# Will this change to a Trainium2 kernel pass its check?

The kernel runs 3 model parts in a row (pythia1b, helium, granmoe) on the 8 cores of one Trainium2 chip. It is written with Tile and Bass and kept as a source tree under src/, which a build step joins into one file. The check builds it, runs it in the instruction-level simulator with the race detector on, and compares the outputs with a reference. The source before the change passes.

## The change

~~~diff
--- a/src/granmoe/project.py
+++ b/src/granmoe/project.py
@@ -1,19 +1,23 @@
 from src.common.exchange import arrival
 from src.common.kit import ALU
 from src.common.norms import inverse_root
-from src.common.shapes import CORES, P
+from src.common.shapes import CORES, HALF, P
 from src.granmoe.config import PAIRS, PAST, SEQS, TILES, WIDTH
 def by_group(ap):
     return ap.rearrange("p g (r a) -> p r a g", a=2)
 def clear(k):
     k.pool.memset(k.a["g_x"], 0.0)
     k.cleared = k.settle("pool", k.pool.memset(k.a["g_mix"], 0.0))
+def keep_residual(k):
+    for j in range(2):
+        k.kept = k.done("pool", k.pool.tensor_copy(k.a["y_last"][:, j], k.a[f"recv_y{j}"][:, 0:4, HALF - SEQS :]))
 def inputs(k, bank):
     k.bank(bank)
+    k.hold(k.pe, k.kept)
     out = k.a.f32(bank, P, TILES * SEQS)
     for j in range(2):
         lane = out.rearrange("p (i j t) -> p j i t", i=4, j=2)[:, j]
-        k.pe.matmul(lane, k.a["ident"], k.a[f"recv_y{j}"][:, 0:4, 168:192], start=j == 0, stop=False, skip_group_check=True)
+        k.pe.matmul(lane, k.a["ident"], k.a["y_last"][:, j], start=j == 0, stop=False, skip_group_check=True)
     k.hold(k.pe, arrival(k, "x"))
     for r in range(CORES):
         last = k.pe.matmul(out, k.a["ident"], k.a["recv_x"][:, r, :], start=False, stop=r == CORES - 1, skip_group_check=True)
--- a/src/helium/plan.py
+++ b/src/helium/plan.py
@@ -17,7 +17,8 @@
     ("send_x", "const", 5632, (P, 192), BF16, "hdown", "decode"),
     ("recv_h0", "act", 27648, (P, 8, HALF), BF16, "hdown", "decode"),
     ("recv_h1", "act", 30720, (P, 8, HALF), BF16, "hdown", "decode"),
-    ("recv_x", "w1", 22528, (P, 8, 192), BF16, "hdown", "decode"),
+    ("recv_x", "act", 6144, (P, 8, 192), BF16, "hdown", "decode"),
+    ("y_last", "const", 6016, (P, 2, 4, 24), BF16, "gate_up", "decode"),
     ("own_h", "act", 14336, (P, 2, HALF), BF16, "decode", "decode"),
     ("piece_h", "w1", 25600, (96, 2, OWN), BF16, "decode", "decode"),
     ("rows_h0", "w1", 0, (96, 2048), BF16, "hdown", "final"),
--- a/src/pythia1b/plan.py
+++ b/src/pythia1b/plan.py
@@ -26,8 +26,8 @@
     ("send_b", "act", 21504, (P, TILES, HALF), BF16, "down_b", "down_a"),
     ("recv_b0", "act", 27648, (P, 8, HALF), BF16, "front", "down_a"),
     ("recv_b1", "act", 30720, (P, 8, HALF), BF16, "front", "down_a"),
-    ("recv_y0", "act", 6144, (P, 8, HALF), BF16, "down_b", "decode"),
-    ("recv_y1", "act", 9216, (P, 8, HALF), BF16, "down_b", "decode"),
+    ("recv_y0", "act", 6144, (P, 8, HALF), BF16, "down_b", "gate_up"),
+    ("recv_y1", "act", 9216, (P, 8, HALF), BF16, "down_b", "gate_up"),
     ("send_early", "w1", 56832, (P, TILES, EARLY), BF16, "down_b", "hdown"),
     ("recv_early", "act", 16896, (P, 8, 2 * EARLY), BF16, "down_b", "hdown"),
     ("send_late", "w1", 26624, (P, TILES, LATE), BF16, "hdown", "decode"),
--- a/src/schedule.py
+++ b/src/schedule.py
@@ -60,19 +60,20 @@
     k.stream.feed(rest, arrival(k, "y1"), sent(k, "y1"), k.keys_read)
     second.down_early(k, range(0, 16, 2))
     second.send_early(k)
+    project.keep_residual(k)
     prepare.load_library(k)
     h_body.squares(k, 0)
     h_body.squares(k, 1)
 def layer_two(k):
     h_body.inputs(k)
+    exchange.signal(k, "read", k.kept, *k.squared, k.h_in_ready[1, 7])
     h_body.gate_and_up(k)
     exchange.signal(k, "gated", k.gate_up_done)
     prepare.clear_parts(k)
     h_body.down_first(k)
-    gated = arrival(k, "gated")
+    exchange.gather(k, "x", k.a["send_x"], k.a["recv_x"], k.shared, arrival(k, "read"))
     jobs = [row_transfer(k.a["piece_b"][:, n, :], k.a["rows_b"][:, n]) for n in range(2)]
-    exchange.to_root(k, [exchange.Job("rows_b", jobs, (*k.pieces_b, gated))])
-    exchange.gather(k, "x", k.a["send_x"], k.a["recv_x"], k.shared, gated)
+    exchange.to_root(k, [exchange.Job("rows_b", jobs, (*k.pieces_b, arrival(k, "gated")))])
     h_body.early_rows(k)
     take(h_body.down_lane(k, 0))
     h_body.send_lane(k, 0)
~~~

## Review

The change moves recv_x into the act region, adds y_last, and makes gather x await the arrival of a new read signal instead of gated. This look is to find out in what order src/schedule.py runs the phases and where the gated signal stands.

~~~text
$ cat -n src/schedule.py | sed -n '1,80p'
1	from src.common import consts, exchange, store, vectors
2	from src.common.exchange import arrival, row_transfer, sent
3	from src.common.kit import take
4	from src.granmoe import body as g_body
5	from src.granmoe import finish as g_finish
6	from src.granmoe import load as g_load
7	from src.granmoe import prepare
8	from src.granmoe import project
9	from src.helium import body as h_body
10	from src.helium import load as h_load
11	from src.pythia1b import load, prompt, second
12	def run(k):
13	    with k.open("constants", ends=("pool",)):
14	        consts.emit(k)
15	        prepare.constants(k)
16	    with k.open("stack") as section:
17	        layer_one(k)
18	        layer_two(k)
19	        layer_three(k)
20	        section.finish("x w_v w_q w_k h_a h_m", k.up_done)
21	        section.finish("w_gate h_up_lo h_up_hi", k.gate_up_done)
22	        store.rows_landed(k, section, "rows_b", sent(k, "part_h1"))
23	        section.finish("rows_early", k.piece_early)
24	        section.finish("rows_h0 rows_h1", k.own_rows)
25	    store.prompt_b(k)
26	    stored(k, "rows_early", store.prompt_early)
27	    stored(k, "rows_h0", store.helium_0)
28	    stored(k, "rows_h1", store.helium_1)
29	    stored(k, "rows_late", store.prompt_late)
30	    with k.open("final"):
31	        g_finish.fold(k, 1)
32	        exchange.all_sent(k)
33	    store.decoded(k)
34	def stored(k, rows, out):
35	    with k.open(rows) as section:
36	        store.rows_landed(k, section, rows)
37	    out(k)
38	def layer_one(k):
39	    for sp_half, act_half in zip(load.prompt(k, 0), load.prompt(k, 1)):
40	        k.stream.load(k.sp, *sp_half)
41	        k.stream.load(k.act, *act_half)
42	    vectors.load_gains(k)
43	    vectors.load_small(k)
44	    k.stream.feed(load.projections(k) + load.up(k) + load.out(k))
45	    vectors.load_own(k)
46	    k.stream.feed(g_load.projections(k) + g_load.past(k, "k_past", "k_past"))
47	    prompt.front(k)
48	    prompt.projections(k)
49	    k.stream.feed(h_load.gate(k) + h_load.up_low(k), k.k_filled)
50	    prompt.attention_and_up(k)
51	    k.hold(k.pool, k.softmax_done)
52	    project.clear(k)
53	    second.up_first_half(k)
54	    k.stream.feed(h_load.up_high(k), k.up_done)
55	    second.down_second_half(k)
56	    second.turn_keys(k)
57	    k.folded_b = [second.gather_half_b(k, lane) for lane in range(2)][-1]
58	    prepare.repeat_keys(k)
59	    rest = h_load.down(k) + g_load.past(k, "v_past", "v_stage") + g_load.output(k)
60	    k.stream.feed(rest, arrival(k, "y1"), sent(k, "y1"), k.keys_read)
61	    second.down_early(k, range(0, 16, 2))
62	    second.send_early(k)
63	    prepare.load_library(k)
64	    h_body.squares(k, 0)
65	    h_body.squares(k, 1)
66	def layer_two(k):
67	    h_body.inputs(k)
68	    h_body.gate_and_up(k)
69	    exchange.signal(k, "gated", k.gate_up_done)
70	    prepare.clear_parts(k)
71	    h_body.down_first(k)
72	    gated = arrival(k, "gated")
73	    jobs = [row_transfer(k.a["piece_b"][:, n, :], k.a["rows_b"][:, n]) for n in range(2)]
74	    exchange.to_root(k, [exchange.Job("rows_b", jobs, (*k.pieces_b, gated))])
75	    exchange.gather(k, "x", k.a["send_x"], k.a["recv_x"], k.shared, gated)
76	    h_body.early_rows(k)
77	    take(h_body.down_lane(k, 0))
78	    h_body.send_lane(k, 0)
79	    exchange.to_root(k, [exchange.Job("rows_early", [row_transfer(k.a["piece_early"], k.a["rows_early"])], (k.piece_early,))])
80	    prepare.sort_values(k)
~~~

That look showed layer_one ending with prepare.load_library and h_body.squares, and layer_two gathering x under the gated arrival. This look is to find out what h_body.inputs, squares and gate_and_up call and whether k.h_in_ready is set there.

~~~text
$ cat -n src/helium/body.py | sed -n '1,80p'
1	from src.common import exchange
2	from src.common.exchange import arrival, sent
3	from src.common.fold import to_rows
4	from src.common.shapes import EARLY
5	from src.helium import down, gate_up, norm
6	from src.pythia1b import finish
7	DOWN_BANKS = (0, 1, 2, 3)
8	def squares(k, lane):
9	    norm.squares(k, lane, sent(k, "part_b0"), sent(k, "part_b1"))
10	def inputs(k):
11	    k.h_in_ready = {}
12	    for lane in range(2):
13	        norm.scale_input(k, lane)
14	    norm.add_squares(k)
15	def gate_and_up(k):
16	    k.joined, k.gated = [None] * 7, [None] * 7
17	    k.act.preload_act_table_set("natural_log_exp_and_others")
18	    filled = gate_up.together(k, (0, 1, 2))
19	    norm.root(k, 1)
20	    k.act.preload_act_table_set("silu_and_others")
21	    gate_up.scale(k, 0, filled)
22	    gate_up.scale(k, 1, filled)
23	    for f in range(4):
24	        gate_up.join(k, f)
25	        if f == 0:
26	            halves = [(slice(96 * n, 96 * n + 96), k.a["piece_b"][:, n, :]) for n in range(2)]
27	            k.pieces_b = to_rows(k, k.a["own_b"], halves, 7, ("dve", "dve"), k.folded_b)
28	        gate_up.scale(k, f + 2, filled if f == 0 else gate_up.single(k, f + 2))
29	    gate_up.join(k, 4)
30	    gate_up.join(k, 5)
31	    gate_up.scale(k, 6, gate_up.single(k, 6))
32	    gate_up.join(k, 6)
33	    k.gate_up_done = k.now("pe")
34	def down_first(k):
35	    for d in range(3):
36	        down.product(k, d, DOWN_BANKS[d], range(6))
37	    opened = finish.residual(k, "early", 4)
38	    for d in range(8):
39	        bank = DOWN_BANKS[d % 4]
40	        down.keep_part(k, d, bank, down.product(k, d, bank, range(6, 7) if d < 3 else range(7)), "act")
41	    k.folded_early = finish.fold_early(k, 4, opened)
42	def down_lane(k, lane):
43	    for n, d in enumerate(range(8 + lane, 16, 2)):
44	        bank = DOWN_BANKS[n % 4]
45	        down.keep_part(k, d, bank, down.product(k, d, bank, range(7)), "dve" if n % 2 else "act")
46	        yield
47	def send_lane(k, lane):
48	    send = exchange.lane_of(k.a["send_h"], lane)
49	    exchange.scatter(k, f"part_h{lane}", send, k.a[f"recv_h{lane}"], k.now("act"), k.now("dve"), arrival(k, "gated"))
50	def early_rows(k):
51	    (k.piece_early,) = to_rows(k, k.a["own_early"], [(slice(0, EARLY), k.a["piece_early"])], 5, ("act",), k.folded_early)
~~~

The schedule look showed where signals and gathers stand, not how they work. This look is to find out how signal, arrival, gather and to_root in src/common/exchange.py count their semaphores and which engine queue they use.

~~~text
$ cat -n src/common/exchange.py | sed -n '1,80p'
1	from typing import NamedTuple
2	from concourse.libnrt import PhysicalAddress
3	from concourse.replica_groups import get_dma_mask_from_physical, logical_to_physical_core_id
4	from src.common.order import Mark
5	from src.common.shapes import CORES, OWN
6	NODE_CORES, ALL_ENGINES = 128, 16
7	class Port:
8	    def __init__(self, k, name):
9	        self.arrived, self.sent = (k.tc.alloc_semaphore(f"{kind}_{name}") for kind in ("arrived", "sent"))
10	        self.total, self.own = 0, k.pool.remote_dma_broadcast_local_sem_inc
11	def _open(k, name, after):
12	    port = k.ports[name] = Port(k, name)
13	    k.hold(k.pool, *after)
14	    return port
15	def _send(k, name, out, in_, after, **pattern):
16	    port = _open(k, name, after)
17	    inst = k.pool.remote_dma_broadcast_einops(out, in_, port.arrived, port.sent, **pattern)
18	    port.total = inst.ins.remote_sem_inc()
19	class Job(NamedTuple):
20	    name: str
21	    transfers: list
22	    after: tuple
23	    from_root: bool = True
24	def to_root(k, jobs):
25	    ports = [Port(k, job.name) for job in jobs]
26	    for port, job in zip(ports, jobs):
27	        senders = range(0 if job.from_root else 1, CORES)
28	        port.total, port.own = sum(_engines(r) for r in senders) * len(job.transfers), ALL_ENGINES * len(job.transfers)
29	        k.ports[job.name] = port
30	    for arm in k.pool.switch_core_id(n=NODE_CORES):
31	        rank = arm.logical % CORES
32	        root = PhysicalAddress.from_phys(logical_to_physical_core_id(arm.logical - rank))
33	        mask = get_dma_mask_from_physical(arm.pa.phys, root.phys)
34	        assert mask.bit_count() == _engines(rank)
35	        for port, job in zip(ports, jobs):
36	            for mark in job.after:
37	                k.pool.wait_ge(mark.sem, mark.value)
38	            sent = 0
39	            if rank or job.from_root:
40	                for to, source in job.transfers:
41	                    k.pool.remote_dma(to(rank), source, port.arrived, port.sent, root.pnc, root.rid, mask)
42	                    sent += _engines(rank)
43	            if rank:
44	                k.pool.sem_inc(port.arrived, port.total)
45	            if sent < port.own:
46	                k.pool.sem_inc(port.sent, port.own - sent)
47	def all_sent(k):
48	    for name in k.ports:
49	        k.hold(k.pool, sent(k, name))
50	def _engines(rank):
51	    return ALL_ENGINES if rank < CORES // 2 else 8
52	def arrival(k, name):
53	    return Mark(k.ports[name].arrived, k.ports[name].total, None)
54	def sent(k, name):
55	    return Mark(k.ports[name].sent, k.ports[name].own, None)
56	def signal(k, name, *after):
57	    port = _open(k, name, after)
58	    inst = k.pool.remote_sem_update_broadcast(port.arrived, port.sent)
59	    port.total = inst.ins.remote_sem_inc()
60	def scatter(k, name, send, recv, *after):
61	    _send(k, name, recv, send, after, rearrange="R p S t -> S p R t")
62	def lane_of(ap, lane):
63	    return ap.rearrange("p (i j) t -> p j i t", j=2)[:, lane]
64	def both_lanes(ap):
65	    return ap.rearrange("p (i j) t -> p i (j t)", j=2)
66	def gather(k, name, mine, every, *after):
67	    _send(k, name, every, mine, after, repeat="R p f -> S p R f")
68	def row_transfer(piece, rows):
69	    return lambda rank: rows[:, rank * OWN : (rank + 1) * OWN], piece
~~~

The schedule look showed sections named constants, stack and final, not the memory plan. This look is to find out which tiles of src/pythia1b/plan.py lie in the act and const regions and over which phases.

~~~text
$ cat -n src/pythia1b/plan.py | sed -n '1,80p'
1	from src.common.arena import BF16, F32
2	from src.common.shapes import EARLY, HALF, LATE, OWN, P, T, TILES
3	BUFFERS = [
4	    ("x", "w1", 0, (P, 3, 2048), BF16, "front", "front"),
5	    ("w_v", "w1", 12288, (P, 2, 2048), BF16, "front", "qk"),
6	    ("w_q", "w1", 20480, (P, 2, 2048), BF16, "front", "qk"),
7	    ("w_k", "w1", 28672, (P, 2, 2048), BF16, "front", "qk"),
8	    ("h_a", "w1", 36864, (P, TILES, T), BF16, "front", "qk"),
9	    ("h_m", "w1", 49280, (P, TILES, T), BF16, "front", "up"),
10	    ("w_up", "w2", 0, (P, 2, 8192), BF16, "front", "up"),
11	    ("w_o", "w3", 0, (P, 2, 2048), BF16, "front", "decode"),
12	    ("w_down", "w3", 8192, (P, 8, 2048), BF16, "front", "decode"),
13	    ("hid_b", "act", 0, (P, 8, HALF), BF16, "attend", "down_b"),
14	    ("hid_a", "act", 3072, (P, 8, HALF), BF16, "up", "decode"),
15	    ("q_t", "act", 6144, (P, 2, T), BF16, "qk", "attend"),
16	    ("k_t", "act", 7680, (P, 2, T), BF16, "qk", "attend"),
17	    ("trig_raw", "act", 9216, (48, 2, 8, 32), BF16, "front", "front"),
18	    ("junk", "act", 12288, (P, 2048), BF16, "front", "front"),
19	    ("v_r", "act", 13824, (P, 3, OWN), BF16, "qk", "attend"),
20	    ("probs", "act", 11520, (P, 3, T), BF16, "attend", "attend"),
21	    ("probs_t", "act", 9216, (P, 3, T), BF16, "attend", "attend"),
22	    ("mix_t", "act", 15360, (P, 2, T), BF16, "attend", "decode"),
23	    ("rope_tab", "act", 16896, (64, 2, T), BF16, "front", "attend"),
24	    ("rope_tmp", "act", 18432, (64, 2, T), F32, "attend", "attend"),
25	    ("x_own", "act", 66176, (P, 3, OWN), BF16, "front", "decode"),
26	    ("send_b", "act", 21504, (P, TILES, HALF), BF16, "down_b", "down_a"),
27	    ("recv_b0", "act", 27648, (P, 8, HALF), BF16, "front", "down_a"),
28	    ("recv_b1", "act", 30720, (P, 8, HALF), BF16, "front", "down_a"),
29	    ("recv_y0", "act", 6144, (P, 8, HALF), BF16, "down_b", "decode"),
30	    ("recv_y1", "act", 9216, (P, 8, HALF), BF16, "down_b", "decode"),
31	    ("send_early", "w1", 56832, (P, TILES, EARLY), BF16, "down_b", "hdown"),
32	    ("recv_early", "act", 16896, (P, 8, 2 * EARLY), BF16, "down_b", "hdown"),
33	    ("send_late", "w1", 26624, (P, TILES, LATE), BF16, "hdown", "decode"),
34	    ("recv_late", "w1", 42496, (P, 8, 2 * LATE), BF16, "hdown", "decode"),
35	    ("own_b", "const", 4096, (P, 2, HALF), BF16, "down_b", "decode"),
36	    ("own_early", "const", 4864, (P, 2, EARLY), BF16, "hdown", "decode"),
37	    ("fold_tmp", "act", 12288, (P, 2, 2 * EARLY), F32, "down_b", "decode"),
38	    ("piece_b", "act", 67712, (96, 2, OWN), BF16, "gate_up", "hdown"),
39	    ("piece_early", "w1", 37376, (P, OWN), BF16, "hdown", "decode"),
40	    ("piece_late", "w1", 37888, (LATE, OWN), BF16, "decode", "decode"),
41	    ("rows_b", "w1", 14336, (96, 2, 2048), BF16, "hdown", "final"),
42	    ("rows_early", "w1", 28672, (P, 2048), BF16, "hdown", "final"),
43	    ("rows_late", "w1", 32768, (LATE, 2048), BF16, "hdown", "final"),
44	    ("gains", "const", 0, (P, 88), F32, "front", "final"),
45	    ("rows_ln", "const", 4096, (8, 1024), BF16, "front", "front"),
46	    ("rows_rms", "const", 6144, (12, OWN), BF16, "front", "front"),
47	    ("rows_qk", "const", 352, (2, OWN), BF16, "front", "front"),
48	    ("rows_up", "act", 18432, (1, 1024), BF16, "front", "front"),
49	    ("rows_out", "act", 68736, (3, OWN), BF16, "front", "decode"),
50	    ("pick_biases", "act", 69248, (3, P), BF16, "front", "decode"),
51	    ("bias", "const", 928, (P, 20), F32, "front", "final"),
52	    ("stats", "const", 1024, (P, 2, 4, 6), F32, "front", "front"),
53	    ("moments", "const", 1312, (P, 2, 2), F32, "front", "front"),
54	    ("norm_scale", "const", 1344, (P, 3), F32, "front", "front"),
55	    ("act_sums", "const", 1376, (P, 4), F32, "front", "front"),
56	    ("row_max", "const", 1408, (P, 3, 2), F32, "front", "down_a"),
57	    ("row_sum", "const", 1440, (P, 3, 2), F32, "front", "down_a"),
58	]
59	GAIN_A, BIAS_A, GAIN_M, BIAS_M, GAIN_H, GAIN_G = 0, 16, 32, 48, 64, 80
60	B_Q, B_K, B_V, B_O, B_DOWN, B_UP, B_OUT = 0, 2, 4, 6, 8, 10, 18
~~~

Hazards so far: recv_x now takes act bytes from 6144 that recv_y0 names too, so late readers of recv_y0 on other cores matter, y_last needs free const bytes at 6016, and the read signal must cover each reader. This look is to find out who reads recv_y, recv_x, y_last or send_x in src.

~~~text
$ grep -rnE 'recv_y|recv_x|y_last|send_x|arrival\(k, .y|k\.shared|"x"' src
src/schedule.py:60:    k.stream.feed(rest, arrival(k, "y1"), sent(k, "y1"), k.keys_read)
src/schedule.py:75:    exchange.gather(k, "x", k.a["send_x"], k.a["recv_x"], k.shared, gated)
src/pythia1b/norm.py:5:    x, root = k.a["x"][:, n, :], k.a["norm_scale"][:, n : n + 1]
src/pythia1b/norm.py:11:    x, stats, moments, sums = k.a["x"], k.a["stats"], k.a["moments"], k.a["act_sums"]
src/pythia1b/spread.py:13:    x = k.a["x"][:, n, :].rearrange("p (i q j) -> p i j q", i=2, j=LANES)
src/pythia1b/plan.py:4:    ("x", "w1", 0, (P, 3, 2048), BF16, "front", "front"),
src/pythia1b/plan.py:29:    ("recv_y0", "act", 6144, (P, 8, HALF), BF16, "down_b", "decode"),
src/pythia1b/plan.py:30:    ("recv_y1", "act", 9216, (P, 8, HALF), BF16, "down_b", "decode"),
src/pythia1b/load.py:6:    return [(f"x{n}_{part}", k.a["x"][:, n, cols], x[:, n, cols]) for n in range(3)]
src/pythia1b/second.py:33:    exchange.gather(k, f"y{lane}", k.a["own_b"][:, lane, :], k.a[f"recv_y{lane}"], folded, arrival(k, f"part_b{lane}"))
src/pythia1b/second.py:39:    exchange.scatter(k, "part_early", both_lanes(k.a["send_early"]), k.a["recv_early"], k.now("act"), arrival(k, "y1"))
src/granmoe/project.py:16:        k.pe.matmul(lane, k.a["ident"], k.a[f"recv_y{j}"][:, 0:4, 168:192], start=j == 0, stop=False, skip_group_check=True)
src/granmoe/project.py:17:    k.hold(k.pe, arrival(k, "x"))
src/granmoe/project.py:19:        last = k.pe.matmul(out, k.a["ident"], k.a["recv_x"][:, r, :], start=False, stop=r == CORES - 1, skip_group_check=True)
src/helium/down.py:20:        k.shared = k.done(name, copy(k.a["send_x"][:, 24 * d : 24 * d + 24], out[:, FIRST:]))
src/helium/norm.py:10:        y, gain = k.a[f"recv_y{lane}"][:, i, :], k.a["gains"][:, GAIN_H + 2 * i + lane : GAIN_H + 2 * i + lane + 1]
src/helium/norm.py:14:    k.squared += (k.done("act", k.act.activation(k.a["h_sq"][:, lane], k.a[f"recv_y{lane}"], ACT.Square)),)
src/helium/plan.py:17:    ("send_x", "const", 5632, (P, 192), BF16, "hdown", "decode"),
src/helium/plan.py:20:    ("recv_x", "w1", 22528, (P, 8, 192), BF16, "hdown", "decode"),
~~~

The grep pointed to src/helium/norm.py lines 10 and 14 as readers of recv_y. This look is to find out which engines run these reads, what marks they set in k.squared and k.h_in_ready, and whether index [1, 7] is the last of the inputs.

~~~text
$ cat -n src/helium/norm.py | sed -n '1,50p'
1	from src.common.exchange import arrival
2	from src.common.kit import ACT, ALU
3	from src.common.norms import inverse_root
4	from src.common.shapes import CORES, HALF, P
5	from src.helium.config import WIDTH
6	from src.pythia1b.plan import GAIN_H
7	def scale_input(k, lane):
8	    k.hold(k.dve, arrival(k, f"y{lane}"))
9	    for i in range(CORES):
10	        y, gain = k.a[f"recv_y{lane}"][:, i, :], k.a["gains"][:, GAIN_H + 2 * i + lane : GAIN_H + 2 * i + lane + 1]
11	        k.h_in_ready[lane, i] = k.done("dve", k.dve.tensor_scalar(k.a[f"h_in{lane}"][:, i, :], y, gain, None, ALU.mult))
12	def squares(k, lane, *free):
13	    k.hold(k.act, arrival(k, f"y{lane}"), *free)
14	    k.squared += (k.done("act", k.act.activation(k.a["h_sq"][:, lane], k.a[f"recv_y{lane}"], ACT.Square)),)
15	def add_squares(k):
16	    sq = k.a["h_sq"]
17	    k.hold(k.dve, *k.squared)
18	    k.settle("dve", k.dve.tensor_tensor(sq[:, 0], sq[:, 0], sq[:, 1], ALU.add))
19	    k.settle("dve", k.dve.tensor_tensor(sq[:, 0, 0:4], sq[:, 0, 0:4], sq[:, 0, 4:8], ALU.add))
20	    k.square_sums = k.done("dve", k.dve.tensor_tensor(sq[:, 0, 0:2], sq[:, 0, 0:2], sq[:, 0, 2:4], ALU.add))
21	def root(k, bank):
22	    k.bank(bank)
23	    k.hold(k.pe, k.square_sums)
24	    out = k.a.f32(bank, P, HALF)
25	    for r in range(2):
26	        last = k.pe.matmul(out, k.a["ones"], k.a["h_sq"][:, 0, r, :], start=r == 0, stop=r == 1)
27	    k.hold(k.act, k.done("pe", last))
28	    k.root_ready = inverse_root(k, k.a["h_root"], out, WIDTH, k.a["eps"])
29	    k.release(bank, k.root_ready)
~~~

The grep showed the y gathers at src/pythia1b/second.py line 33 and the part_early scatter at line 39. This look is to find out which waits stand before recv_y is filled and on which engine send_early runs.

~~~text
$ cat -n src/pythia1b/second.py | sed -n '1,60p'
1	from src.common import exchange
2	from src.common.exchange import arrival, both_lanes, lane_of
3	from src.common.shapes import EARLY, HALF
4	from src.granmoe import prepare
5	from src.pythia1b import finish, mlp
6	RESIDUAL_BANK = 1
7	KEY_BANKS = (0, 2, 3, 4)
8	EARLY_TOKENS, LATE_TOKENS = slice(0, EARLY), slice(EARLY, HALF)
9	def up_first_half(k):
10	    for f, bank in enumerate((4, 5, 1, 6, 7, 0, 2, 3)):
11	        mlp.gelu(k, f, 0, bank, mlp.up(k, f, 0, bank))
12	    k.up_done = k.now("pe")
13	    for _ in prepare.fold_weights(k):
14	        pass
15	    k.weights_folded = k.now("dve")
16	def down_second_half(k):
17	    for lane in range(2):
18	        for i in range(8):
19	            d = 2 * i + lane
20	            mlp.down_tiles(k, [d], 1, slice(0, HALF), 4 + i % 4, k.a["send_b"][:, d : d + 1, :])
21	        exchange.scatter(k, f"part_b{lane}", lane_of(k.a["send_b"], lane), k.a[f"recv_b{lane}"], k.now("act"))
22	        if lane == 0:
23	            k.opened_b = finish.residual(k, "b", RESIDUAL_BANK)
24	def turn_keys(k):
25	    transposed = [prepare.transpose_keys(k, group, bank) for group, bank in enumerate(KEY_BANKS)]
26	    k.hold(k.dve, k.weights_folded)
27	    k.hold(k.act, k.weights_folded)
28	    for group, bank in enumerate(KEY_BANKS):
29	        prepare.keep_keys(k, group, bank, transposed[group], ("dve", "act")[group % 2])
30	    k.keys_made = (k.now("dve"), k.now("act"))
31	def gather_half_b(k, lane):
32	    folded = finish.fold_b(k, lane, RESIDUAL_BANK, k.opened_b)
33	    exchange.gather(k, f"y{lane}", k.a["own_b"][:, lane, :], k.a[f"recv_y{lane}"], folded, arrival(k, f"part_b{lane}"))
34	    return folded
35	def down_early(k, tiles):
36	    for d in tiles:
37	        mlp.down_tiles(k, [d, d + 1], 0, EARLY_TOKENS, (5, 6, 7, 4)[d // 2 % 4], k.a["send_early"][:, d : d + 2, :])
38	def send_early(k):
39	    exchange.scatter(k, "part_early", both_lanes(k.a["send_early"]), k.a["recv_early"], k.now("act"), arrival(k, "y1"))
40	def down_late(k, banks):
41	    for n, bank in enumerate(banks):
42	        d = 4 * n
43	        yield from mlp.down_steps(k, range(d, d + 4), 0, LATE_TOKENS, bank, k.a["send_late"][:, d : d + 4, :], step=2)
44	def send_late(k, *after):
45	    exchange.scatter(k, "part_late", both_lanes(k.a["send_late"]), k.a["recv_late"], *after)
46	    k.down_done = k.now("pe")
~~~

keep_residual has no hold of its own; Pool last held arrival y1 in send_early, line 39, and no line read so far makes Pool hold arrival y0. This look is to find out how src/common/order.py implements hold, Count and Section, and whether it drops waits.

~~~text
$ cat -n src/common/order.py | sed -n '1,80p'
1	from typing import NamedTuple
2	ENGINES = ("pe", "act", "dve", "pool", "sp")
3	class Mark(NamedTuple):
4	    sem: object
5	    value: int
6	    section: str | None
7	class Count:
8	    def __init__(self, k, name, step=1):
9	        self.k, self.sem, self.step, self.value = k, k.tc.alloc_semaphore(name), step, 0
10	    def mark(self, inst):
11	        inst.then_inc(self.sem, self.step)
12	        self.value += self.step
13	        return self.now()
14	    def now(self):
15	        return Mark(self.sem, self.value, self.k.section.name)
16	class Bank:
17	    def __init__(self, number):
18	        self.number, self.free = number, ()
19	class Section:
20	    def __init__(self, k, name, ends):
21	        self.k, self.name, self.ends, self.finished = k, name, ends, {}
22	    def finish(self, names, *marks):
23	        for name in names.split():
24	            self.finished[name] = marks
25	    def __enter__(self):
26	        k = self.k
27	        assert k.section is None
28	        k.section, k.seen = self, {}
29	        for count in k.all_counts():
30	            count.value = 0
31	        for bank in k.banks:
32	            bank.free = ()
33	        k.a.touched.clear()
34	        k.loaded.clear()
35	        self.done = {}
36	        k.tc.no_sync_barrier()
37	        self.critical = k.tc.tile_critical(name=self.name, done=self.done)
38	        self.critical.__enter__()
39	        return self
40	    def __exit__(self, kind, value, trace):
41	        k = self.k
42	        if kind is None:
43	            self.list_done()
44	        k.section = None
45	        stop = self.critical.__exit__(kind, value, trace)
46	        if kind is None:
47	            k.tc.no_sync_barrier()
48	        return stop
49	    def list_done(self):
50	        k = self.k
51	        ends = [k.counts[name].now() for name in self.ends if k.counts[name].value]
52	        lists = {(m.sem, m.value): [] for marks in self.finished.values() for m in marks}
53	        free = {f"bank{b.number}": b.free for b in k.banks}
54	        for name in sorted(k.a.touched):
55	            marks = self.finished.get(name) or free.get(name) or ends
56	            for mark in marks:
57	                assert mark.section == self.name, f"{name}: finished at a mark of section {mark.section}"
58	                lists.setdefault((mark.sem, mark.value), []).append(k.a.whole(name))
59	        for c in k.all_counts():
60	            if c.value:
61	                lists.setdefault((c.sem, c.value), [])
62	        self.done.update(lists)
63	def hold(k, engine, marks):
64	    for mark in marks:
65	        if mark is None:
66	            continue
67	        assert mark.section in (None, k.section.name), f"a mark of section {mark.section} is waited for in {k.section.name}"
68	        key = (id(engine), id(mark.sem))
69	        if k.seen.get(key, 0) < mark.value:
70	            engine.wait_ge(mark.sem, mark.value)
71	            k.seen[key] = mark.value
~~~

Reads of recv_y0 by Pool need arrival y0, while send_early names y1 alone. The y0 and y1 gathers leave from the same Pool engine at second.py line 33, so the order of their deliveries bears on the y0 hazard. This look is to find out what docs says on the order of two broadcasts sent from one Pool queue.

~~~text
$ grep -rnE '(in order|FIFO|same (ring|queue|peer)|overtak|out of order|ordered).*|remote_dma_broadcast' docs
(library or docs, not printed)
~~~

The docs grep named lines 423 to 427 of docs/trainium-docs/engines/05-dma-engines.md as deciding order between DMAs. This look is to find out exactly what that section guarantees for the writes of two transfers on one queue.

~~~text
$ cat -n docs/trainium-docs/engines/05-dma-engines.md | sed -n '418,436p'
(library or docs, not printed)
~~~

The plan look left open which engine reads rows_rms, placed at const 6144 in phase front, whose bytes y_last now takes. This look is to find out in src/common/vectors.py who reads that tile and whether Pool follows that reader.

~~~text
$ cat -n src/common/vectors.py | sed -n '20,80p'
20	    for n, name in enumerate(("cos", "sin")):
21	        v = k.ins["pythia1b_" + name].rearrange("(p j) e -> p j e", j=8)
22	        k.small["trig"].mark(k.sp.dma_start(out=k.a["trig_raw"][:, n], in_=v))
23	    for out, in_ in _rows(k, OTHERS):
24	        k.small["biases"].mark(k.sp.dma_start(out=out, in_=in_))
25	    for n, name in enumerate(("cos", "sin")):
26	        k.small["biases"].mark(k.sp.dma_start(out=k.a["row_trig"][:, n, :], in_=k.ins["granmoe_" + name][:, :]))
27	def load_own(k):
28	    rank = k.sp.partition_id()
29	    k.is_root = rank < 1
30	    own = k.ins["pythia1b_x"][:, bass.ds(rank * OWN, OWN)].rearrange("(n p) d -> p n d", p=P)
31	    k.small["rest"].mark(k.sp.dma_start(out=k.a["x_own"], in_=own))
32	def _transposed(k, name, rows, lanes, out):
33	    source = k.a[name].rearrange("r (q j) -> r j q", j=lanes)
34	    for j in range(lanes):
35	        last = k.pe.transpose(out[:, j, :rows], source[:, j, :], k.a["ident"][:rows, :rows])
36	    return last
37	def transpose_gains(k):
38	    k.bank(3)
39	    k.hold(k.pe, k.small["gains"].now())
40	    ln = k.a.bf16(3, P, 64).rearrange("p (j r) -> p j r", j=8)
41	    k.hold(k.act, k.done("pe", _transposed(k, "rows_ln", 8, 8, ln)))
42	    k.gains_made = k.done("act", k.act.copy(k.a["gains"][:, :64].rearrange("p (r j) -> p j r", j=8), ln))
43	    k.release(3, k.gains_made)
44	def transpose_others(k, banks, pause):
45	    for bank in banks:
46	        k.bank(bank)
47	    k.hold(k.pe, k.small["trig"].now(), k.small["biases"].now())
48	    flat, bias = k.a.bf16(banks[0], P, 2 * T + 56)[:, 2 * T :], k.a["bias"]
49	    up, out = flat[:, :16].rearrange("p (j r) -> p j r", j=8), flat[:, 16:24].rearrange("p (j r) -> p j r", j=2)
50	    qk, rms = flat[:, 24:28].rearrange("p (t r) -> p t r", t=2), flat[:, 28:52].rearrange("p (j r) -> p j r", j=2)
51	    _transposed(k, "rows_up", 1, 8, up)
52	    _transposed(k, "rows_out", 3, 2, out)
53	    _transposed(k, "rows_rms", 12, 2, rms)
54	    for t in range(2):
55	        k.pe.transpose(qk[:, t, :], k.a["rows_qk"][:, P * t : P * (t + 1)], k.a["ident"][:2, :2])
56	    for which, bank in enumerate(banks):
57	        pause()
58	        table = k.a.f32(bank, 64, T).rearrange("p (t j) -> p j t", j=8)
59	        for j in range(8):
60	            for half in range(2):
61	                rows = k.a["trig_raw"][:, which, j, :]
62	                last = k.pe.matmul(table[32 * half : 32 * half + 32, j, :], rows, k.a["ident"][:48, :48], start=True, stop=True)
63	    here = k.a.f32(banks[1], P, T + 64)[:, T:].rearrange("p (w e) -> p w e", w=2)
64	    last = k.pe.matmul(here, k.a["ones"][:1, :], k.a["row_trig"], start=True, stop=True)
65	    k.hold(k.act, k.done("pe", last))
66	    k.act.copy(k.a["g_trig"], here)
67	    k.act.copy(bias[:, B_Q : B_K + 2].rearrange("p (r t) -> p t r", t=2), qk)
68	    k.act.copy(bias[:, B_V : B_DOWN + 2].rearrange("p (r j) -> p j r", j=2), out[:, :, :3])
69	    k.act.copy(bias[:, B_UP : B_UP + 8], up[:, :, 0])
70	    k.biases_made = k.done("act", k.act.copy(k.a["gains"][:, 64:].rearrange("p (r j) -> p j r", j=2), rms))
71	    for which, bank in enumerate(banks):
72	        k.tables_made = k.done("act", k.act.copy(k.a["rope_tab"][:, which, :], k.a.f32(bank, 64, T)))
73	        k.release(bank, k.tables_made)
74	    k.hold(k.pool, k.biases_made)
75	    k.done("pool", k.pool.tensor_tensor(bias[:, B_OUT:], bias[:, B_O:B_DOWN], bias[:, B_DOWN : B_DOWN + 2], ALU.add))
~~~

For rows_rms, vectors.py lines 53, 70 and 74 put Pool behind its PE reads, which closes the bytes that y_last shares with that tile. The docs say queue order does not prove a landed write. This look is to find out each wait on y0 or y1 in src.

~~~text
$ grep -rnE '(arrival|sent)\(k, (f?"y|name|rows|f")|arrived|all_sent' src
src/schedule.py:32:        exchange.all_sent(k)
src/schedule.py:60:    k.stream.feed(rest, arrival(k, "y1"), sent(k, "y1"), k.keys_read)
src/common/exchange.py:9:        self.arrived, self.sent = (k.tc.alloc_semaphore(f"{kind}_{name}") for kind in ("arrived", "sent"))
src/common/exchange.py:17:    inst = k.pool.remote_dma_broadcast_einops(out, in_, port.arrived, port.sent, **pattern)
src/common/exchange.py:41:                    k.pool.remote_dma(to(rank), source, port.arrived, port.sent, root.pnc, root.rid, mask)
src/common/exchange.py:44:                k.pool.sem_inc(port.arrived, port.total)
src/common/exchange.py:47:def all_sent(k):
src/common/exchange.py:49:        k.hold(k.pool, sent(k, name))
src/common/exchange.py:52:def arrival(k, name):
src/common/exchange.py:53:    return Mark(k.ports[name].arrived, k.ports[name].total, None)
src/common/exchange.py:54:def sent(k, name):
src/common/exchange.py:58:    inst = k.pool.remote_sem_update_broadcast(port.arrived, port.sent)
src/common/store.py:5:    k.hold(k.sp, arrival(k, rows), *more)
src/pythia1b/finish.py:29:    k.hold(k.dve, arrival(k, f"part_b{lane}"))
src/pythia1b/second.py:33:    exchange.gather(k, f"y{lane}", k.a["own_b"][:, lane, :], k.a[f"recv_y{lane}"], folded, arrival(k, f"part_b{lane}"))
src/pythia1b/second.py:39:    exchange.scatter(k, "part_early", both_lanes(k.a["send_early"]), k.a["recv_early"], k.now("act"), arrival(k, "y1"))
src/helium/norm.py:8:    k.hold(k.dve, arrival(k, f"y{lane}"))
src/helium/norm.py:13:    k.hold(k.act, arrival(k, f"y{lane}"), *free)
src/helium/finish.py:6:    k.hold(k.dve, arrival(k, f"part_h{j}"))
src/helium/finish.py:12:    k.hold(k.pe, arrival(k, f"part_h{j}"))
~~~

The grep over src showed y0 awaited at src/helium/norm.py lines 8 and 13, both placed after keep_residual. No wait on arrival y0 precedes the Pool copy of recv_y0.

## Verdict

1. The change copies recv_y0 and recv_y1 columns into y_last on Pool, then lets recv_x take act bytes 6144 to 9216, formerly recv_y0's.
2. Bytes: y_last takes const 6016 to 6400 (2*4*24*2 = 384), after send_x (5632 + 384 = 6016). rows_rms at 6144 ends in front; vectors.py lines 53, 70 and 74 put Pool behind its readers. recv_x lies after recv_y0's span in the plan. The byte hazard with these tiles is closed.
3. Overwrite by x: the read signal holds k.kept, both k.squared marks and k.h_in_ready[1, 7], the last of the DVE reads, and the gather awaits its arrival. The overwrite hazard is closed.
4. Counts and order: signal opens its own port; gated is still awaited by rows_b and send_lane. No cycle was seen among the lines read.
5. Before, PE read recv_y late, likely after the DVE and ACT marks of norm.py lines 8 and 13, which await each lane. Now Pool reads it in layer_one with no hold in keep_residual.
6. Pool has awaited arrival y1 in second.py line 39, which covers recv_y1. The waits on y0 are norm.py lines 8 and 13, on DVE and ACT, issued later. Semaphores y0 and y1 are separate, and the DMA page says queue order does not prove a landed write. The copy of recv_y0 is unordered with the peers' writes. How the detector models this was not read; a data race weighs most.

Forecast: data race.

## The check

~~~text
tile_stack_pythia1b_helium_granmoe.py: 42 modules, 1615 lines
E   concourse.bass_interp.WorkerRaceCondition: Worker process crashed during simulation: 1 (exit code 1), 5 (exit code 1), 6 (exit code 1), 7 (exit code 1), 8 (exit code 1)
E   Worker 1 raised bass_rust.RaceCondition: Multi-core race on timed_kernel/recv_y0_1525: prior op issued by core 0, current op issued by core 0 (detected on core 0)
E   READ(timed_kernel/recv_y0_1525) without proper synchronization with prior op WRITE(timed_kernel/recv_y0_1525) that updates arrived_y0 to 2, but this READ only waited on arrived_y0 >= 0.
E   Prior Instruction I-1528 :  PL RemoteDMABroadcastHostgenTriggerAnt wait:S[arrived_part_b0]>=16 out=[dt.bfloat16@timed_kernel/recv_y0_1525_set:[[1536, 128], [1, 1536]]] in=[dt.bfloat16@timed_kernel/own_b_1523_set:[[384, 128], [1, 192]]] contiguous_bytes=384 remote_sem=122 remote_sem_name=arrived_y0 local_sem_update=SyncUpdate(sync_type='semaphore', id=123, ant_name='sent_y0', update_mode='sem-add-imm', update_value=16, update_reg=None) src_stride_d=0 src_stride_i=262144 src_stride_j=0 dst_stride_s=384 dst_stride_i=262144 dst_stride_j=0 dim_i=128 dim_j=1 dst_shared=False cce=0 cce_dtype=0 replica_group_size=8 port_peer_only=False  layer=timed_kernel
E   Current Instruction I-1762 :  PL TensorCopy out=[dt.bfloat16@timed_kernel/y_last_1761_set:[[192, 128], [1, 96]]] in=[dt.bfloat16@timed_kernel/recv_y0_1525_set+168:[[1536, 128], [192, 4], [1, 24]]]  update:S[count_pool]++1 layer=timed_kernel
E   Prior WRITE AP: PhysicalAccessPattern(ap=[[1536, 128], [1, 192]], offset=0, dtype=dt.bfloat16, dynamic_ap_info=None, memref='timed_kernel/recv_y0_1525', memsetref='timed_kernel/recv_y0_1525_set', shape_register=None, bass_ap=None)
E   Current READ AP: PhysicalAccessPattern(ap=[[1536, 128], [192, 4], [1, 24]], offset=168, dtype=dt.bfloat16, dynamic_ap_info=None, memref='timed_kernel/recv_y0_1525', memsetref='timed_kernel/recv_y0_1525_set', shape_register=None, bass_ap=None)
E   Shadow view of prior WRITE:1262
E   Shadow view of current READ:1331
E   Prior Instruction Traceback:
E     File "test_sim_stack_pythia1b_helium_granmoe.py", line 1161, in test_tile_stack_pythia1b_helium_granmoe
E       _rtest()
E     File "test_sim_stack_pythia1b_helium_granmoe.py", line 867, in test_tile_stack_pythia1b_helium_granmoe
E       _ret = tile_stack_pythia1b_helium_granmoe_kernel(tc, ins, outs)
E     File "src/main.py:23, in tile_stack_pythia1b_helium_granmoe_kernel
E       schedule__run(k)
E     File "src/schedule.py:17, in schedule__run
E       schedule__layer_one(k)
E     File "src/schedule.py:57, in schedule__layer_one
E       k.folded_b = [pythia1b_second__gather_half_b(k, lane) for lane in range(2)][-1]
E     File "src/pythia1b/second.py:33, in pythia1b_second__gather_half_b
E       common_exchange__gather(k, f"y{lane}", k.a["own_b"][:, lane, :], k.a[f"recv_y{lane}"], folded, common_exchange__arrival(k, f"part_b{lane}"))
E     File "src/common/exchange.py:67, in common_exchange__gather
E       common_exchange___send(k, name, every, mine, after, repeat="R p f -> S p R f")
E     File "src/common/exchange.py:17, in common_exchange___send
E       inst = k.pool.remote_dma_broadcast_einops(out, in_, port.arrived, port.sent, **pattern)
E     File "concourse/bass.py", line 830, in remote_dma_broadcast_einops
E   Current Instruction Traceback:
E     File "test_sim_stack_pythia1b_helium_granmoe.py", line 1161, in test_tile_stack_pythia1b_helium_granmoe
E       _rtest()
E     File "test_sim_stack_pythia1b_helium_granmoe.py", line 867, in test_tile_stack_pythia1b_helium_granmoe
E       _ret = tile_stack_pythia1b_helium_granmoe_kernel(tc, ins, outs)
E     File "src/main.py:23, in tile_stack_pythia1b_helium_granmoe_kernel
E       schedule__run(k)
E     File "src/schedule.py:17, in schedule__run
E       schedule__layer_one(k)
E     File "src/schedule.py:63, in schedule__layer_one
E       granmoe_project__keep_residual(k)
E     File "src/granmoe/project.py:13, in granmoe_project__keep_residual
E       k.kept = k.done("pool", k.pool.tensor_copy(k.a["y_last"][:, j], k.a[f"recv_y{j}"][:, 0:4, common_shapes__HALF - granmoe_config__SEQS :]))
E   caused by RuntimeError: in instruction I-1762: OpDebugInfo(OpDebugInfoData { op_name: None, tensorizer_id: None, filename: Some("tile_stack_pythia1b_helium_granmoe.py"), lineno: Some(660), bass_funcname: Some("granmoe_project__keep_residual"), kernel_name: Some("test_tile_stack_pythia1b_helium_granmoe:timed_kernel"), 
E   (The other workers' errors are in this exception's `raised`, and on stderr.)
1 failed
~~~

## Finding the cause

The detector reports the Pool TensorCopy I-1762 from project.py line 13 against the y0 broadcast write. What remains to find out is whether a Pool hold on each lane's arrival lets the whole check pass.

The message names READ of recv_y0 by Pool TensorCopy I-1762 (keep_residual, src/granmoe/project.py line 13) against the write of broadcast I-1528 (second.py line 33), which updates arrived_y0 to 2, while the read waited on arrived_y0 >= 0. keep_residual, added by the change and called at line 63 of the changed src/schedule.py, copies both lanes without a hold. Pool has awaited arrived_y1 in send_early (second.py line 39), which covers lane 1, but the waits on arrived_y0 stand in helium/norm.py lines 8 and 13, on DVE and ACT, after the copy. The patch makes Pool await each lane's arrival before its copy.

~~~diff
--- a/src/granmoe/project.py
+++ b/src/granmoe/project.py
@@ -10,6 +10,7 @@
     k.cleared = k.settle("pool", k.pool.memset(k.a["g_mix"], 0.0))
 def keep_residual(k):
     for j in range(2):
+        k.hold(k.pool, arrival(k, f"y{j}"))
         k.kept = k.done("pool", k.pool.tensor_copy(k.a["y_last"][:, j], k.a[f"recv_y{j}"][:, 0:4, HALF - SEQS :]))
 def inputs(k, bank):
     k.bank(bank)
~~~

The hold adds a Pool wait on arrived_y0 and drops the repeated one on arrived_y1, so the reported race should go away. The overwrite by recv_x stays guarded by the read signal. The check likely passes with matching outputs.

~~~text
tile_stack_pythia1b_helium_granmoe.py: 42 modules, 1616 lines
Relative error of output 0 in the simulator: 4.123e-03
Relative error of output 1 in the simulator: 4.884e-03
Relative error of output 2 in the simulator: 4.895e-03
1 passed
~~~

## Why

The added keep_residual in src/granmoe/project.py copies columns of recv_y0 and recv_y1 on Pool with no hold. Pool had awaited arrived_y1 in send_early (src/pythia1b/second.py line 39), but not arrived_y0. The failing run reported a RaceCondition: the Pool TensorCopy read recv_y0 having waited on arrived_y0 >= 0, while the broadcast from second.py line 33 updates that semaphore to 2. The patch added one line, a Pool hold on each lane's arrival before its copy, and the check passed; the two runs differ in that line alone.

To carry away: the Pool copy behind arrived_y1 alone raced on recv_y0 and held once arrived_y0 was awaited too, while in every version the DVE and ACT reads in src/helium/norm.py stand behind a hold on their own lane's arrival.

Read before the verdict: src/schedule.py:1-80, src/helium/body.py:1-80, src/common/exchange.py:1-80, src/pythia1b/plan.py:1-80, src/helium/norm.py:1-50, src/pythia1b/second.py:1-60, src/common/order.py:1-80, docs/trainium-docs/engines/05-dma-engines.md:418-436, src/common/vectors.py:20-80.
